# Will this change to a Trainium2 kernel pass its check?

The kernel runs 3 model parts in a row (internlm, longf, tinymoe) on the 8 cores of one Trainium2 chip. It is written with Tile and Bass and kept as a source tree under src/, which a build step joins into one file. The check builds it, runs it in the instruction-level simulator with the race detector on, and compares the outputs with a reference. The source before the change passes.

## The change

~~~diff
--- a/src/internlm/loads.py
+++ b/src/internlm/loads.py
@@ -17,11 +17,11 @@
     yield x[0]
     yield from projection_loads(k, plan, 0, (1, 2))
     yield x[1]
+    yield from projection_loads(k, plan, 1, (1, 2))
     yield from angle_loads(k, plan, 0)
-    yield from projection_loads(k, plan, 1, (1, 2))
+    yield x[2]
     yield from projection_loads(k, plan, 0, (0,))
     yield from projection_loads(k, plan, 1, (0,))
-    yield x[2]
     yield from angle_loads(k, plan, 1)
     yield from x[3:]
 def output_loads(k, plan, core):
--- a/src/internlm/plan.py
+++ b/src/internlm/plan.py
@@ -7,12 +7,11 @@
         a = k.arena
         tiles = range(TILES)
         self.x = [a.sbuf("x", [P, WIDTH], BF16, C + 4096 * i, "load-attn1") for i in tiles]
-        size, at, self.w = STEPS // CHUNKS, C + 20_480, []
-        for c in range(CHUNKS):
-            self.w.append([])
-            for name, width in WEIGHTS:
-                self.w[c].append(a.sbuf(name, [P, size, width], BF16, at, "load-attn1"))
-                at += size * width * 2
+        s, self.w = k.area(C + 20_480, C + 36_864), [[None] * len(WEIGHTS) for _ in range(CHUNKS)]
+        for w in (1, 2, 0):
+            for c in range(CHUNKS):
+                name, width = WEIGHTS[w]
+                self.w[c][w] = s.take(name, [P, STEPS // CHUNKS, width], BF16, "load-attn1" if w else "load-attn2")
         self.xT = Ring(a, "xT", [P, STEPS, P], BF16, A, 2, "attn1")
         s = k.area(GATHERED, D + 36_864)
         self.near_parts = {i: s.take("near_parts", [P, READ], BF16, "load-attn2") for i in tiles if i}
@@ -22,7 +21,7 @@
         self.y_near = {i: s.take("y_near", [P, READ], BF16, "load-attn2") for i in tiles if i}
         self.y_rows = {i: s.take("y_rows", [ROWS, READ], BF16, "attn1-ffn2") for i in tiles if i}
         self.x_rows = s.take("x_rows", [OWN, WIDTH], BF16, "load-crit2")
-        self.first_xT = a.sbuf("first_xT", [P, STEPS, P], BF16, s.at, "attn1")
+        self.first_xT = a.sbuf("first_xT", [P, STEPS, P], BF16, s.at, "attn1-attn2")
         self.y_far = s.take("y_far", [OWN, FAR], BF16, "crit2-moe")
         self.y_first = s.take("y_first", [ROWS, READ], BF16, "crit2-moe")
         self.far = k.nc.dram_tensor("far", [CORES, OWN, FAR], BF16)
--- a/src/score.py
+++ b/src/score.py
@@ -20,6 +20,8 @@
 flip_query = step("flip_query")
 weigh = step("weigh")
 flip_weights = step("flip_weights")
+begin_weights = step("begin_weights")
+end_weights = step("end_weights")
 mix = step("mix")
 near_part = step("near_part")
 near_sum = step("near_sum")
@@ -67,23 +69,24 @@
 load_lower = step("load_lower")
 INTERNLM = (
     spread_gain(), wake(20), scale(0), flip(0), stats(0), load_w_o(), load_biases(), load_rows(), load_lift(1),
-    kv(0, 0), scale(1), flip(1), stats(1), scale(2), kv(0, 1), turn_key(), load_heads(), late_consts(),
-    kv(1, 0), flip(2), kv(1, 1), flip_key(), q(1, 0), stats(2), q(1, 1), scale(3), turn(1), stats(3),
-    kv(2, 0), flip(3), kv(2, 1), flip_heads(1), q(2, 0), weigh(1), q(2, 1), scale(4), turn(2),
-    kv(3, 0), flip_weights(1), kv(3, 1), flip_heads(2), mix(1), q(3, 0), weigh(2), near_part(1), q(3, 1), turn(3), stats(4),
-    flip(4), flip_weights(2), kv(4, 0), flip_heads(3), mix(2), weigh(3), kv(4, 1), near_part(2), near_sum(1), q(4, 0), q(4, 1),
-    flip_weights(3), turn(4), mix(3), q(0, 0), near_part(3), q(0, 1), mark(1), load_lift(0, after=1), load_lower(0),
+    kv(0, 0), scale(1), flip(1), stats(1), kv(0, 1), turn_key(), scale(2), load_heads(),
+    kv(1, 0), kv(1, 1), flip_key(), flip(2), stats(2), q(1, 0), q(1, 1), scale(3), turn(1),
+    kv(2, 0), flip(3), stats(3), kv(2, 1), flip_heads(1), q(2, 0), weigh(1), q(2, 1), scale(4), turn(2), late_consts(),
+    kv(3, 0), flip_weights(1), kv(3, 1), flip_heads(2), mix(1), q(3, 0), weigh(2), q(3, 1), turn(3), near_part(1), stats(4),
+    flip(4), flip_weights(2), kv(4, 0), flip_heads(3), mix(2), weigh(3), kv(4, 1), near_part(2), q(4, 0), q(4, 1),
+    flip_weights(3), turn(4), mix(3), flip_heads(4), near_part(3),
 )
 CROSSING = (
-    turn_query(), near_sum(2), near_consts(), flip_heads(4), flip_query(), weigh(4), flip2(0), project2(0), near_sum(3), flip_heads2(0),
-    flip_weights(4), weigh(0), flip2(1), mix(4), project2(1), near_part(4), flip_heads2(1), flip2(2), project2(2), flip_heads2(2),
+    near_sum(1), near_sum(2), near_sum(3), mark_sent(1), load_lift(0, 0, after=1), near_consts(), flip2(0), project2(0), flip2(1),
+    flip_heads2(0), project2(1), flip_heads2(1), begin_weights(4), flip2(2), project2(2), end_weights(4), flip_heads2(2),
 )
 LONGF = (
-    near_attend(0), near(0), near_attend(1), flip_weights(0), far_part(1), near_attend(2), near_attend(3), mix(0),
-    flip_rows(), weigh2(0), near_sum(4),
-    near(1), far_part(2), near(2), near(3), near(4), near(5), near(6),
-    far_part(3), weigh2(1), flip2(3), project2(3), load_small(),
-    near(7), mark_sent(3), load_lift(2, after=3), flip_heads2(3), far_part(4), far_part(0), load_own(), widen_gain(),
+    near_attend(0), near(0), near_attend(1), flip_weights(4), q(0, 0), near_attend(2), mix(4), near_attend(3), mark_sent(2),
+    load_lift(0, 1, after=2), load_lower(0),
+    near_part(4), q(0, 1), turn_query(), flip_rows(), flip_query(), far_part(1), weigh(0),
+    near(1), near(2), far_part(2), near_sum(4), near(3), near(4), near(5), near(6),
+    flip_weights(0), mix(0), far_part(3), flip2(3), project2(3), load_small(),
+    near(7), mark_sent(3), load_lift(2, after=3), flip_heads2(3), far_part(4), far_part(0), weigh2(0), weigh2(1), load_own(), widen_gain(),
 )
 TINYMOE = (
     flip3(), far_sum(), links(), flip_weights2(0), mix2(0), weigh2(2), flip_weights2(1), lift(0, 0), mix2(1), lift(0, 1),
~~~

## Review

The diff moves tiles in plan.py, reorders loads and score.py, and adds the steps begin_weights, end_weights and mark_sent(1). Where are these steps, first_xT and load-attn2 defined and used across src/?

~~~text
$ grep -rnE 'begin_weights|end_weights|def mark|mark_sent|first_xT|load-attn2|attn1-attn2|def area|def take|def step|load_lift|flip_weights\b' src
src/tinymoe/pipeline.py:10:    def step(self, k, plan, x, before, sums):
src/score.py:6:def step(name):
src/score.py:22:flip_weights = step("flip_weights")
src/score.py:48:mark_sent = step("mark_sent")
src/score.py:66:load_lift = step("load_lift")
src/score.py:69:    spread_gain(), wake(20), scale(0), flip(0), stats(0), load_w_o(), load_biases(), load_rows(), load_lift(1),
src/score.py:73:    kv(3, 0), flip_weights(1), kv(3, 1), flip_heads(2), mix(1), q(3, 0), weigh(2), near_part(1), q(3, 1), turn(3), stats(4),
src/score.py:74:    flip(4), flip_weights(2), kv(4, 0), flip_heads(3), mix(2), weigh(3), kv(4, 1), near_part(2), near_sum(1), q(4, 0), q(4, 1),
src/score.py:75:    flip_weights(3), turn(4), mix(3), q(0, 0), near_part(3), q(0, 1), mark(1), load_lift(0, after=1), load_lower(0),
src/score.py:79:    flip_weights(4), weigh(0), flip2(1), mix(4), project2(1), near_part(4), flip_heads2(1), flip2(2), project2(2), flip_heads2(2),
src/score.py:82:    near_attend(0), near(0), near_attend(1), flip_weights(0), far_part(1), near_attend(2), near_attend(3), mix(0),
src/score.py:86:    near(7), mark_sent(3), load_lift(2, after=3), flip_heads2(3), far_part(4), far_part(0), load_own(), widen_gain(),
src/score.py:91:    weigh2(3), mix2(2), lift(0, 2), lift(0, 3), flip_weights2(3), mix2(3), own(0), load_lower(1), load_lift(3),
src/score.py:93:    spread_norm(0), spread_norm(1), lower(0), lift(2, 0), lift(2, 1), own(1), lift(2, 2), lift(2, 3), own(2), mark_sent(6),
src/score.py:94:    load_lift(4, after=6), load_lower(3), load_lower(4), gate(2), lower(1), expert(3), own_lift(0), own_lift(1), own_lift(2),
src/schedule.py:74:            "begin_weights": lambda i: attention1.begin_weights(k, p, i),
src/schedule.py:75:            "end_weights": lambda i: attention1.end_weights(k, p, i),
src/schedule.py:76:            "flip_weights": lambda i: attention1.flip_weights(k, p, i),
src/schedule.py:106:            lambda: attention2.flip_weights(k, p, group),
src/schedule.py:121:            "mark_sent": lambda n: k.marks.pass_by(k.nc.gpsimd, n),
src/schedule.py:138:            "flip_weights2": lambda j: attention2.flip_weights(k, p, tile(j)),
src/schedule.py:155:        def step(x):
src/schedule.py:173:            "load_lift": lambda x, *which: self.load(loads3.lift_loads(k, p, x, which or (0, 1))),
src/internlm/tokens.py:21:    xT = plan.flipped[i] = plan.xT.take() if i else plan.first_xT
src/internlm/plan.py:18:        self.near_parts = {i: s.take("near_parts", [P, READ], BF16, "load-attn2") for i in tiles if i}
src/internlm/plan.py:22:        self.y_near = {i: s.take("y_near", [P, READ], BF16, "load-attn2") for i in tiles if i}
src/internlm/plan.py:25:        self.first_xT = a.sbuf("first_xT", [P, STEPS, P], BF16, s.at, "attn1")
src/internlm/plan.py:30:        self.near_part = Ring(a, "near_part", [P, READ], BF16, B + 33_792, 2, "attn1-attn2")
src/internlm/plan.py:50:        self.mix = k.area(X_OWN, Y_ALL).ring("mix", [P, QUERIES, P], BF16, TILES, "attn1-attn2")
src/internlm/attention.py:16:def begin_weights(k, plan, i):
src/internlm/attention.py:22:def end_weights(k, plan, i):
src/internlm/attention.py:25:    begin_weights(k, plan, i)
src/internlm/attention.py:26:    end_weights(k, plan, i)
src/internlm/attention.py:27:def flip_weights(k, plan, i):
src/common/arena.py:45:    def take(self, name, shape, dtype, life):
src/common/arena.py:52:    def take(self, name, shape, dtype):
src/common/arena.py:61:    def take(self):
src/common/program.py:28:    def area(self, start=CONSTANTS_END, end=END):
src/longf/plan.py:9:        self.w_qkv = s.take("w2_qkv", [P, STEPS, QKV], BF16, "load-attn2")
src/longf/attention.py:41:def flip_weights(k, plan, group):
~~~

The grep showed the step table in src/schedule.py, where mark_sent(n) passes marks on gpsimd, first_xT taken in tokens.py:21, and begin_weights and end_weights at attention.py:16 and 22. What do the step names do in schedule.py, and how are loads and after= handled?

~~~text
$ cat -n src/schedule.py | sed -n '20,98p'
20	from src.tinymoe import experts as experts3
21	from src.tinymoe import loads as loads3
22	from src.tinymoe import output as output3
23	from src.tinymoe import tokens as tokens3
24	from src.tinymoe.pipeline import Pipeline
25	from src.tinymoe.plan import Plan as Plan3
26	LATER_SENDS = 8
27	class Schedule:
28	    def __init__(self, k):
29	        self.k = k
30	        self.one, self.two, self.three = Plan1(k), Plan2(k), Plan3(k)
31	        self.links = ExitStack()
32	        self.link = self.mark = None
33	        self.steps = self.internlm() | self.longf() | self.tinymoe()
34	    def connect(self, outs, sends, stream=None, spare=0):
35	        self.links.close()
36	        self.link = self.links.enter_context(exchange(self.k.tc, outs, sends, stream, spare))
37	    def play(self, steps):
38	        for step in steps:
39	            self.mark = step.after
40	            self.steps[step.name](*step.numbers)
41	    def load(self, loads):
42	        self.k.stream.load(loads, self.mark)
43	    def begin(self):
44	        self.load(loads1.first_loads(self.k, self.one))
45	        self.core, self.pool_core = self.k.nc.sync.partition_id(), self.k.nc.gpsimd.partition_id()
46	        one, two = self.one, self.two
47	        arrivals = (*one.near_parts.values(), *one.y_near.values(), *one.far_parts, two.near_mix_all, two.near_parts, two.near_out_rows)
48	        self.connect([t[:] for t in arrivals], len(arrivals), spare=LATER_SENDS)
49	    def internlm(self):
50	        k, p = self.k, self.one
51	        def kv(i, c):
52	            if c == 0:
53	                qkv1.open_bank(k, p, i)
54	            qkv1.project(k, p, i, c, (1, 2), c == 0, (i, c) == (0, 1))
55	        def q(i, c):
56	            if (i, c) == (0, 0):
57	                qkv1.open_bank(k, p, i)
58	            qkv1.project(k, p, i, c, (0,), (i, c) == (0, 0), c == 1)
59	        return {
60	            "load_w_o": lambda: self.load(loads1.output_loads(k, p, self.core)),
61	            "stats": lambda i: tokens1.statistics(k, p, i),
62	            "flip": lambda i: tokens1.flip_tokens(k, p, i),
63	            "spread_gain": lambda: tokens1.spread_gain(k, p),
64	            "scale": lambda i: tokens1.scale_tokens(k, p, i),
65	            "kv": kv,
66	            "q": q,
67	            "turn": lambda i: qkv1.turn_heads(k, p, i),
68	            "turn_key": lambda: qkv1.turn_heads(k, p, 0, qkv1.KEY),
69	            "turn_query": lambda: qkv1.turn_heads(k, p, 0, qkv1.QUERY),
70	            "flip_key": lambda: qkv1.flip_heads(k, p, 0, qkv1.KEY),
71	            "flip_query": lambda: qkv1.flip_heads(k, p, 0, qkv1.QUERY),
72	            "flip_heads": lambda i: qkv1.flip_heads(k, p, i),
73	            "weigh": lambda i: attention1.weigh(k, p, i),
74	            "begin_weights": lambda i: attention1.begin_weights(k, p, i),
75	            "end_weights": lambda i: attention1.end_weights(k, p, i),
76	            "flip_weights": lambda i: attention1.flip_weights(k, p, i),
77	            "mix": lambda i: attention1.mix_values(k, p, i),
78	            "near_part": lambda i: output1.near_part(k, self.link, p, i),
79	            "near_sum": lambda i: output1.near_sum(k, self.link, p, i),
80	            "far_part": lambda i: output1.far_part(k, self.link, p, i),
81	            "far_sum": lambda: output1.far_sum(k, p),
82	            "send_far": lambda: output1.send_far(self.link, p),
83	            "store_near": lambda *tiles: output1.store_near(k, p, tiles),
84	            "store_far": lambda: output1.store_far(k, self.link, p),
85	        }
86	    def longf(self):
87	        k, p = self.k, self.two
88	        def last_links():
89	            arrivals = (p.mix_all, p.midT_all, *p.parts, self.three.parts, self.three.y_all)
90	            self.connect([*(t[:] for t in arrivals), self.one.far[:, :, :], self.one.first[:, :, :]], 8, "last")
91	        group = attention2.near_group()
92	        tile = attention2.tile_group
93	        near_steps = (
94	            lambda: near.begin_projection(k, p, self.one),
95	            lambda: near.end_projection(k, p),
96	            lambda: near.norm_mid(k, p),
97	            lambda: near.flip_mid(k, p),
98	            lambda: near.lift(k, p),
~~~

The same grep placed mark_sent at schedule.py:121 and load_lift at 173, so the rest of that table is needed too. What do mark_sent, mark and the load steps do in lines 99 to 178?

~~~text
$ cat -n src/schedule.py | sed -n '99,178p'
99	            lambda: near.begin_lower(k, p),
100	            lambda: near.lower(k, self.link, p),
101	            lambda: near.sum_parts(k, self.link, p),
102	        )
103	        near_attention = (
104	            lambda: attention2.score_heads(k, p, group),
105	            lambda: attention2.soften(k, p, group),
106	            lambda: attention2.flip_weights(k, p, group),
107	            lambda: (attention2.mix_values(k, p, group, p.near_mix[:]), attention2.gather_near(self.link, p)),
108	        )
109	        own_steps = (
110	            lambda: attention2.scatter_own(self.link, p),
111	            lambda: own.project(k, p),
112	            lambda: own.gather_mid(k, self.link, p),
113	            lambda: own.scatter_parts(self.link, p, 0),
114	            lambda: own.scatter_parts(self.link, p, 1),
115	            lambda: own.add(k, p),
116	            lambda: own.finish(k, p),
117	            lambda: own.send(self.link, p),
118	        )
119	        return {
120	            "mark": lambda n: k.marks.pass_by(k.nc.tensor, n),
121	            "mark_sent": lambda n: k.marks.pass_by(k.nc.gpsimd, n),
122	            "hold_sends": lambda n: k.marks.hold_sends(n),
123	            "late_consts": lambda: k.consts.late(),
124	            "wake": lambda n: keep_warm(k.nc, k.flips.take("warm", [P, P], F32)[:], k.consts.ident[:], n),
125	            "warm": lambda n, bank=0: keep_warm(k.nc, k.arena.psum("warm", [P, 512], F32, bank)[:], p.w_o[:, 0, 0:512], 2 * n),
126	            "near_consts": lambda: near.constants(k, p),
127	            "flip_rows": lambda: params2.flip_rows(k, p),
128	            "spread_norm": lambda n: own.spread_norm(k, p, n),
129	            "flip2": lambda j: tokens2.flip_tokens(k, p, self.one, j),
130	            "project2": lambda j: qkv2.project(k, p, j),
131	            "flip_heads2": lambda j: qkv2.flip_heads(k, p, j),
132	            "links": last_links,
133	            "load_heads": lambda: self.load(loads2.head_loads(k, p, self.pool_core)),
134	            "load_biases": lambda: self.load(loads2.bias_loads(k, p, self.core)),
135	            "load_rows": lambda: self.load(loads2.row_loads(k, p)),
136	            "load_own": lambda: loads2.load_own_rows(k, p, self.one),
137	            "weigh2": lambda j: attention2.weigh(k, p, tile(j)),
138	            "flip_weights2": lambda j: attention2.flip_weights(k, p, tile(j)),
139	            "mix2": lambda j: attention2.mix_values(k, p, tile(j), attention2.owned(p, j)),
140	            "near_attend": lambda n: near_attention[n](),
141	            "near": lambda n: near_steps[n](),
142	            "own": lambda n: own_steps[n](),
143	            "own_lift": lambda f: own.lift(k, p, f),
144	            "own_lower": lambda s: own.lower(k, p, s),
145	        }
146	    def tinymoe(self):
147	        k, p = self.k, self.three
148	        sums, hidden = {}, {}
149	        def lift(x, *quarters):
150	            for quarter in quarters or range(4):
151	                experts3.lift(k, p, x, quarter, sums.setdefault(x, []))
152	        def gate(x):
153	            hidden[x] = experts3.gate(k, p, x, sums[x])
154	        pipeline = Pipeline(k.tc)
155	        def step(x):
156	            hidden[x] = pipeline.step(k, p, x, hidden[x - 1], self.sums)
157	        def lower(x):
158	            if x == 0:
159	                self.sums = experts3.output_banks(k)
160	            experts3.lower(k, p, x, hidden[x], self.sums)
161	        last_steps = (
162	            lambda: (output3.partial(k, p, self.sums), output3.scatter(self.link, p)),
163	            lambda: output3.finish(k, self.link, p),
164	            lambda: self.link.collect(
165	                [self.two.landed, p.landed],
166	                lambda: (own.store_output(k, self.two), output3.store(k, p)),
167	                ENGINE.SP,
168	                ENGINE.Activation,
169	            ),
170	        )
171	        return {
172	            "load_small": lambda: self.load(loads3.small_loads(k, p)),
173	            "load_lift": lambda x, *which: self.load(loads3.lift_loads(k, p, x, which or (0, 1))),
174	            "load_lower": lambda x: self.load(loads3.lower_loads(k, p, x)),
175	            "widen_gain": lambda: k.nc.scalar.copy(p.gain[:], p.gain_raw[:]),
176	            "flip3": lambda: tokens3.flip_tokens(k, p, self.two),
177	            "scales": lambda: tokens3.scales(k, p),
178	            "factors": lambda: tokens3.factors(k, p),
~~~

Schedule.py showed q(0,0) opening a bank at line 57 via qkv1.open_bank, mark at 120 on the tensor queue and mark_sent at 121 on gpsimd. The diff moves q(0,*) and turn_query into LONGF. Which PSUM ring do open_bank and project in src/internlm/qkv.py take?

~~~text
$ cat -n src/internlm/qkv.py | sed -n '1,75p'
1	from src.common.evac import copy, scaled
2	from src.common.pe import flip
3	from src.common.types import ALU, BF16, F32, P
4	from src.internlm.config import CHUNKS, HEAD, QKV, QUERIES, STEPS, TURNED, WEIGHTS
5	QUERY, KEY = range(QUERIES), range(QUERIES, TURNED)
6	SIZE = STEPS // CHUNKS
7	def spot(weight):
8	    at = sum(width for _, width in WEIGHTS[:weight])
9	    return slice(at, at + WEIGHTS[weight][1])
10	def open_bank(k, plan, i):
11	    plan.projected[i] = k.heads.take("qkv", [P, QKV], F32)
12	def project(k, plan, i, chunk, weights, start, stop):
13	    out, xT = plan.projected[i], plan.flipped[i]
14	    for n in range(SIZE):
15	        for w in weights:
16	            first, last = (n, w) == (0, weights[0]), (n, w) == (SIZE - 1, weights[-1])
17	            rhs = plan.w[chunk][w][:, n, :]
18	            lhsT = xT[:, chunk * SIZE + n, :]
19	            k.nc.tensor.matmul(out[:, spot(w)], lhsT=lhsT, rhs=rhs, start=start and first, stop=stop and last, skip_group_check=True)
20	def turn_heads(k, plan, i, heads=range(TURNED)):
21	    nc, count, some = k.nc, len(heads), slice(heads[0], heads[-1] + 1)
22	    root, qkv = plan.root[:, i : i + 1], plan.projected[i]
23	    raw, part, qk = plan.raw.take(), plan.part.take(), plan.qk.take()
24	    wide = qkv[:, heads[0] * HEAD : (heads[-1] + 1) * HEAD]
25	    scaled(nc, "act", raw[:, some].rearrange("t h e -> t (h e)"), wide, root)
26	    if heads[-1] == KEY[0]:
27	        scaled(nc, "act", plan.v[:, i, :], qkv[:, TURNED * HEAD :], root)
28	    views = (raw[:, some], part[:, 0, some], part[:, 1, some], qk[:, some])
29	    pairs, straight, crossed, out = (t.rearrange("t h (two e) -> t h two e", two=2) for t in views)
30	    cos, sin = plan.angles_of(i)
31	    cos = cos.unsqueeze(1).unsqueeze(1).to_broadcast([P, count, 2, HEAD // 2])
32	    sin = sin.unsqueeze(1).to_broadcast([P, count, HEAD // 2])
33	    nc.vector.tensor_tensor(straight, pairs, cos, ALU.mult)
34	    for half in range(2):
35	        nc.vector.tensor_tensor(crossed[:, :, half, :], pairs[:, :, 1 - half, :], sin, ALU.mult)
36	    for half, op in enumerate((ALU.subtract, ALU.add)):
37	        nc.vector.tensor_tensor(out[:, :, half, :], straight[:, :, half, :], crossed[:, :, half, :], op)
38	    plan.heads[i] = qk
39	def flip_heads(k, plan, i, heads=range(TURNED)):
40	    bank = k.flips.take("flip", [P, len(heads), P], BF16)
41	    flip(k.nc, bank, [plan.heads[i][:, h, :] for h in heads], k.consts.ident)
42	    copy(k.nc, "dve", plan.qkT[:, i, heads[0] : heads[-1] + 1], bank[:])
~~~

qkv.py lines 10-11 take a slot of k.heads, held from q(0,0) until turn_query reads it. Which other steps take k.heads, k.flips or other rings and banks of program.py?

~~~text
$ grep -rnE 'k\.heads|k\.flips|self\.(heads|flips) =|\.psum\(|PsumRing|self\.[a-z_]+ = .*Ring|scores\.take|k\.[a-z]+\.take|k\.marks|pass_by|hold_sends' src
src/tinymoe/tokens.py:10:        bank, mine = k.flips.take("flip", [P, SOURCE_STEPS // 2, TOKENS], BF16), range(b, SOURCE_STEPS, 2)
src/tinymoe/tokens.py:21:    total = k.sums.take("squares", [TOKENS, 1], F32)
src/tinymoe/tokens.py:32:    root = k.sums.take("root", [P, TOKENS], F32)
src/tinymoe/tokens.py:35:    factor = k.sums.take("factor", [P, EXPERTS, TOKENS], F32)
src/tinymoe/experts.py:5:    return [k.lifts.take("lift", [P, HIDDEN_STEPS, TOKENS], F32) for _ in range(count)]
src/tinymoe/experts.py:41:    return [k.arena.psum("down3", [TOKENS, BANK_COLUMNS], F32, bank) for bank in (1, 6, 7)][: WIDTH // BANK_COLUMNS]
src/score.py:49:hold_sends = step("hold_sends")
src/schedule.py:120:            "mark": lambda n: k.marks.pass_by(k.nc.tensor, n),
src/schedule.py:121:            "mark_sent": lambda n: k.marks.pass_by(k.nc.gpsimd, n),
src/schedule.py:122:            "hold_sends": lambda n: k.marks.hold_sends(n),
src/schedule.py:124:            "wake": lambda n: keep_warm(k.nc, k.flips.take("warm", [P, P], F32)[:], k.consts.ident[:], n),
src/schedule.py:125:            "warm": lambda n, bank=0: keep_warm(k.nc, k.arena.psum("warm", [P, 512], F32, bank)[:], p.w_o[:, 0, 0:512], 2 * n),
src/internlm/tokens.py:10:        columns, bank = slice(n * size, (n + 1) * size), k.spread.take("gain", [P, size], F32)
src/internlm/tokens.py:24:        bank = k.flips.take("flip", [P, HALF, P], BF16)
src/internlm/output.py:26:        sums(k, k.flips, plan, [i], columns, [plan.near_parts[i][:, columns]], plan.y_rows[i][:, columns], engine)
src/internlm/plan.py:30:        self.near_part = Ring(a, "near_part", [P, READ], BF16, B + 33_792, 2, "attn1-attn2")
src/internlm/plan.py:31:        self.far_part = Ring(a, "far_part", [P, WIDTH], BF16, B + 25_600, 2, "proj1-attn2")
src/internlm/plan.py:32:        self.junk = Ring(a, "junk", [P, WIDTH], BF16, A + 24_576, 1, "load-attn1")
src/internlm/plan.py:33:        self.xg = Ring(a, "xg", [P, WIDTH], BF16, A + 28_672, 2, "load-attn1")
src/internlm/attention.py:31:        bank = k.turns.take("turn", [P, count, P], BF16)
src/internlm/attention.py:36:    out = k.mixes.take("mix", [HEAD, QUERIES, P], F32)
src/internlm/qkv.py:11:    plan.projected[i] = k.heads.take("qkv", [P, QKV], F32)
src/internlm/qkv.py:40:    bank = k.flips.take("flip", [P, len(heads), P], BF16)
src/common/arena.py:55:        return self.arena.psum(name, shape, dtype, bank)
src/common/order.py:4:    def pass_by(self, engine, n):
src/common/order.py:9:    def hold_sends(self, n):
src/common/program.py:13:        self.flips = Banks(self.arena, [0, 1])
src/common/program.py:19:        self.heads = Banks(self.arena, [6, 7])
src/longf/params.py:8:    bank = k.flips.take("flip", [P, BLOCKS, 8], BF16)
src/longf/tokens.py:9:    bank = k.flips.take("flip", [P, STEPS, P], BF16)
src/longf/near.py:21:    return [k.near.take(name, [count, HALF], F32) for _ in range(2)]
src/longf/near.py:40:        bank = k.flips.take("flip", [P, STEPS // 2, NEAR], BF16)
src/longf/near.py:47:    bank = k.sums.take("near_hidden", [P, HIDDEN_STEPS, NEAR], F32)
src/longf/own.py:10:    out = k.lone.take("out2", [P, HALF], F32)
src/longf/own.py:19:    bank = k.lone.take("flip", [P, BLOCKS, P], BF16)
src/longf/own.py:28:    out = k.sums.take("spread", [P, HALF], F32)
src/longf/own.py:34:    bank = k.own.take("hidden2", [P, TOKENS], F32)
src/longf/own.py:38:    bank = k.own.take("down2", [P, TOKENS], F32)
src/longf/own.py:53:    bank = k.lone.take("rows", [P, BLOCKS, P], F32)
src/longf/attention.py:23:    out = k.scores.take("score2", [group.count, width], F32)
(44 lines in all)
~~~

The diff calls k.area and schedule.py calls k.stream.load and k.marks; the first grep placed area at program.py:28 and take at arena.py:45 to 61. What do the rings and areas in src/common/program.py hold?

~~~text
$ cat -n src/common/program.py | sed -n '1,60p'
1	from src.common.arena import END, SMALL, Area, Arena, Banks
2	from src.common.consts import Consts
3	from src.common.order import Marks
4	from src.common.stream import Stream
5	CONSTANTS_END = SMALL + 1376
6	class Program:
7	    def __init__(self, tc, ins, outs, stack):
8	        self.tc, self.nc, self.ins, self.outs = tc, tc.nc, ins, outs
9	        self.arena = Arena(tc, stack)
10	        self.consts = Consts(self.nc, Area(self.arena, SMALL, CONSTANTS_END))
11	        self.marks = Marks(tc)
12	        self.stream = Stream(tc, self.marks)
13	        self.flips = Banks(self.arena, [0, 1])
14	        self.spread = Banks(self.arena, [2, 3, 4, 5])
15	        self.pairs = Banks(self.arena, [2, 3])
16	        self.wide = Banks(self.arena, [2, 3, 4, 5], width=2)
17	        self.turns = Banks(self.arena, [5, 4])
18	        self.mixes = Banks(self.arena, [5])
19	        self.heads = Banks(self.arena, [6, 7])
20	        self.parts = Banks(self.arena, [4, 5])
21	        self.far = Banks(self.arena, [6, 7])
22	        self.near = Banks(self.arena, [2, 3])
23	        self.scores = Banks(self.arena, [4, 5, 0, 1, 4, 5, 4, 5, 4, 5])
24	        self.sums = Banks(self.arena, [6, 7])
25	        self.lifts = Banks(self.arena, [2, 3, 4, 5])
26	        self.lone = Banks(self.arena, [0])
27	        self.own = Banks(self.arena, [0, 4, 5])
28	    def area(self, start=CONSTANTS_END, end=END):
29	        return Area(self.arena, start, end)
~~~

The first grep placed take at arena.py:45, 52 and 61, and the diff places the moved weights with takes from an area. What does the lifetime string on a tile mean?

~~~text
$ cat -n src/common/arena.py | sed -n '1,75p'
1	from math import prod
2	from src.common.types import BYTES
3	SLOT = 36_864
4	A, B, C, D = (n * SLOT for n in range(4))
5	SMALL = 4 * SLOT
6	END = 212_800
7	BANK = 2048
8	PHASES = ("load", "attn1", "proj1", "attn2", "crit2", "ffn2", "moe", "moe2", "out")
9	def size_of(shape, dtype):
10	    return -(-prod(shape[1:]) * BYTES[dtype] // 32) * 32
11	class Arena:
12	    def __init__(self, tc, stack):
13	        self.pool = stack.enter_context(tc.sbuf_pool(name="arena", bufs=1))
14	        self.banks = stack.enter_context(tc.psum_pool(name="banks", bufs=1))
15	        self.spots = []
16	        self.count = 0
17	    def fresh(self, name):
18	        self.count += 1
19	        return f"{name}_{self.count}"
20	    def claim(self, name, at, size, life):
21	        first, last = (PHASES.index(x) for x in (life.split("-") * 2)[:2])
22	        assert at % 32 == 0 and at + size <= END, (name, at, size)
23	        for other, lo, hi, since, until in self.spots:
24	            clash = at < hi and lo < at + size and first <= until and since <= last
25	            assert not clash, f"{name} and {other} share bytes"
26	        self.spots.append((name, at, at + size, first, last))
27	    def put(self, name, shape, dtype, at):
28	        label = self.fresh(name)
29	        return self.pool.tile(list(shape), dtype, name=label, tag=label, offset=at)
30	    def sbuf(self, name, shape, dtype, at, life):
31	        self.claim(name, at, size_of(shape, dtype), life)
32	        return self.put(name, shape, dtype, at)
33	    def psum(self, name, shape, dtype, bank):
34	        assert bank + -(-prod(shape[1:]) * BYTES[dtype] // BANK) <= 8, name
35	        label = self.fresh(name)
36	        return self.banks.tile(list(shape), dtype, name=label, tag=label, offset=bank * BANK)
37	class Area:
38	    def __init__(self, arena, start, end):
39	        self.arena, self.at, self.end = arena, start, end
40	    def _room(self, name, shape, dtype, count=1):
41	        at = self.at
42	        self.at += size_of(shape, dtype) * count
43	        assert self.at <= self.end, f"{name} ends at {self.at}, past {self.end}"
44	        return at
45	    def take(self, name, shape, dtype, life):
46	        return self.arena.sbuf(name, shape, dtype, self._room(name, shape, dtype), life)
47	    def ring(self, name, shape, dtype, count, life):
48	        return Ring(self.arena, name, shape, dtype, self._room(name, shape, dtype, count), count, life)
49	class Banks:
50	    def __init__(self, arena, banks, width=1):
51	        self.arena, self.places, self.turn = arena, banks[::width], 0
52	    def take(self, name, shape, dtype):
53	        bank = self.places[self.turn % len(self.places)]
54	        self.turn += 1
55	        return self.arena.psum(name, shape, dtype, bank)
56	class Ring:
57	    def __init__(self, arena, name, shape, dtype, at, count, life):
58	        self.arena, self.name, self.shape, self.dtype, self.at, self.count, self.turn = arena, name, list(shape), dtype, at, count, 0
59	        self.size = size_of(shape, dtype)
60	        arena.claim(name, at, self.size * count, life)
61	    def take(self):
62	        at = self.at + self.size * (self.turn % self.count)
63	        self.turn += 1
64	        return self.arena.put(self.name, self.shape, self.dtype, at)
~~~

program.py lines 13-27 gave fixed banks: near and pairs share 2 and 3, heads, far and sums share 6 and 7, and scores walks 4, 5, 0, 1. Arena shows PSUM has no lifetime assertion. Hazards to check: banks that may be held from near(0) on, from q(0,0) to turn_query, and from begin_weights(4) on. Which banks do weigh, flip_weights and mix of internlm attention take?

~~~text
$ cat -n src/internlm/attention.py | sed -n '1,60p'
1	from src.common.evac import copy
2	from src.common.pe import chain, flip
3	from src.common.softmax import exponents, normalize
4	from src.common.types import BF16, F32, P
5	from src.internlm.config import HEAD, QUERIES, SCALE, TILES
6	BANK_TILES = 4
7	def score(k, plan, i, g):
8	    ring = k.pairs if i < BANK_TILES else k.wide
9	    out = ring.take("score", [P, i + 1, P], F32)
10	    query, keys = plan.qkT[:, i, g, :], plan.qkT[:, :, QUERIES, :]
11	    for first in range(0, i + 1, BANK_TILES):
12	        last = min(first + BANK_TILES, i + 1)
13	        k.nc.tensor.matmul(out[:, first:last, :], lhsT=query, rhs=keys[:, first:last, :], start=True, stop=last <= i)
14	    chain(k.nc, out[:, i, :], [(k.consts.ident[:], k.consts.upto[:])], start=False)
15	    return out
16	def begin_weights(k, plan, i):
17	    scores = [score(k, plan, i, g)[:].rearrange("t j r -> t (j r)") for g in range(QUERIES)]
18	    tiles = plan.weighted[i] = [plan.weights.take() for _ in range(QUERIES)]
19	    flat = [t[:].rearrange("t j r -> t (j r)")[:, : (i + 1) * P] for t in tiles]
20	    plan.scored[i] = flat, plan.small.take()[:]
21	    exponents(k.nc, flat, scores, SCALE, plan.scored[i][1])
22	def end_weights(k, plan, i):
23	    normalize(k.nc, *plan.scored[i])
24	def weigh(k, plan, i):
25	    begin_weights(k, plan, i)
26	    end_weights(k, plan, i)
27	def flip_weights(k, plan, i):
28	    count = i + 1
29	    turned = plan.weightsT.take()
30	    for g, engine in enumerate(("dve", "act")):
31	        bank = k.turns.take("turn", [P, count, P], BF16)
32	        flip(k.nc, bank, [plan.weighted[i][g][:, j, :] for j in range(count)], k.consts.ident)
33	        copy(k.nc, engine, turned[:, :count, g, :], bank[:])
34	    plan.weighted[i] = turned
35	def mix_values(k, plan, i):
36	    out = k.mixes.take("mix", [HEAD, QUERIES, P], F32)
37	    chain(k.nc, out[:], [(plan.v[:, j, :], plan.weighted[i][:, j]) for j in range(i + 1)])
38	    plan.mixed[i] = plan.mix.take()
39	    copy(k.nc, "act", plan.mixed[i][:], out[:])
~~~

program.py showed scores as a ten-entry walk over banks 4, 5, 0, 1, and the bank grep pointed to src/longf/attention.py:23 as its taker. weigh2(0) now falls after far_part(0), next to weigh2(1). Which banks does each scoring take, and where are they read?

~~~text
$ cat -n src/longf/attention.py | sed -n '1,75p'
1	from dataclasses import dataclass
2	from src.common.evac import copy
3	from src.common.pe import chain, flip
4	from src.common.softmax import softmax
5	from src.common.types import BF16, CORES, F32, P
6	from src.longf.config import HEAD, HEADS, NEAR, NEAR_TILES, SCALE, TILES
7	@dataclass(frozen=True)
8	class Group:
9	    queries: slice
10	    count: int
11	    keys: range
12	def near_group():
13	    return Group(slice(1, 2 * NEAR, 2), NEAR, range(NEAR_TILES))
14	def tile_group(j):
15	    return Group(slice(j * P, (j + 1) * P), P, range(max(0, j - 1), min(TILES, j + 2)))
16	def masks(k, plan, group):
17	    if group.count == NEAR:
18	        return [(0, plan.near_mask)]
19	    own = group.queries.start // P
20	    return [(n * P, k.consts.since if key < own else k.consts.upto) for n, key in enumerate(group.keys) if key != own]
21	def score(k, plan, group, h):
22	    width = len(group.keys) * P
23	    out = k.scores.take("score2", [group.count, width], F32)
24	    mine = slice(h * HEAD, (h + 1) * HEAD)
25	    keys = plan.qkT[mine, 1, group.keys[0] * P : (group.keys[-1] + 1) * P]
26	    k.nc.tensor.matmul(out[:], lhsT=plan.qkT[mine, 0, group.queries], rhs=keys, start=True, stop=False)
27	    adds = masks(k, plan, group)
28	    for last, (at, mask) in enumerate(adds, 1):
29	        pair = (k.consts.ident[: group.count, : group.count], mask[:])
30	        chain(k.nc, out[:, at : at + mask.shape[-1]], [pair], start=False, stop=last == len(adds))
31	    return out
32	def score_heads(k, plan, group):
33	    plan.scored[group] = [score(k, plan, group, h)[:] for h in range(HEADS)]
34	def soften(k, plan, group):
35	    tiles = plan.weighted[group] = [plan.weights.take() for _ in range(HEADS)]
36	    flat = [t[: group.count].rearrange("t j r -> t (j r)")[:, : len(group.keys) * P] for t in tiles]
37	    softmax(k.nc, flat, plan.scored[group], SCALE, plan.small.take()[: group.count])
38	def weigh(k, plan, group):
39	    score_heads(k, plan, group)
40	    soften(k, plan, group)
41	def flip_weights(k, plan, group):
42	    turned = []
43	    for h, engine in enumerate(("dve", "act")):
44	        bank = k.flips.take("flip", [P, len(group.keys), group.count], BF16)
45	        weights = plan.weighted[group][h]
46	        flip(k.nc, bank, [weights[: group.count, n, :] for n in range(len(group.keys))], k.consts.ident)
47	        turned.append(plan.weightsT.take())
48	        copy(k.nc, engine, turned[h][:, : len(group.keys), : group.count], bank[:])
49	    plan.weighted[group] = turned
50	def mix_values(k, plan, group, out):
51	    sums = k.sums.take("mix2", [P, group.count], F32)
52	    for h in range(HEADS):
53	        at = 2 * HEADS * HEAD + h * HEAD
54	        turned = plan.weighted[group][h]
55	        pairs = [(plan.qkv[:, key, at : at + HEAD], turned[:, n, : group.count]) for n, key in enumerate(group.keys)]
56	        chain(k.nc, sums[h * HEAD : (h + 1) * HEAD, :], pairs)
57	    copy(k.nc, "act", out, sums[:] if group.count == NEAR else sums[:].rearrange("e (s t) -> e s t", s=CORES))
58	def owned(plan, j):
59	    return plan.mix[:].rearrange("e (s j t) -> e s j t", s=CORES, j=TILES)[:, :, j, :]
60	def gather_near(link, plan):
61	    link.gather(plan.near_mix_all[:], plan.near_mix[:], "R e t -> S e R t")
62	def scatter_own(link, plan):
63	    link.scatter(plan.mix_all[:], plan.mix[:], "R e (S t) -> S e R t")
~~~

attention.py line 8 gives weigh(0) the pairs banks 2 and 3, now between near(0) and near(1), and longf line 51 takes a sums bank between q(0,0) and turn_query. The ring grep was cut at 40 of 44 lines. Which takers of heads, sums, pairs, wide, near, parts and far does src/ hold in full?

~~~text
$ grep -rnE 'k\.(heads|sums|pairs|wide|near|parts|far|lone|own)\b' src
src/tinymoe/tokens.py:21:    total = k.sums.take("squares", [TOKENS, 1], F32)
src/tinymoe/tokens.py:32:    root = k.sums.take("root", [P, TOKENS], F32)
src/tinymoe/tokens.py:35:    factor = k.sums.take("factor", [P, EXPERTS, TOKENS], F32)
src/internlm/output.py:22:        share(k, k.parts, plan, i, columns, part[:, columns], engine)
src/internlm/output.py:34:        share(k, k.parts, plan, i, columns, out, ("act", "dve")[n % 2])
src/internlm/output.py:41:        sums(k, k.far, plan, tiles, columns, landings, out, ("act", "dve")[n % 2])
src/internlm/output.py:43:        sums(k, k.far, plan, [0], columns, [plan.far_parts[0][:, columns]], plan.y_first[:, columns], engine)
src/internlm/attention.py:8:    ring = k.pairs if i < BANK_TILES else k.wide
src/internlm/qkv.py:11:    plan.projected[i] = k.heads.take("qkv", [P, QKV], F32)
src/longf/near.py:21:    return [k.near.take(name, [count, HALF], F32) for _ in range(2)]
src/longf/near.py:47:    bank = k.sums.take("near_hidden", [P, HIDDEN_STEPS, NEAR], F32)
src/longf/own.py:10:    out = k.lone.take("out2", [P, HALF], F32)
src/longf/own.py:19:    bank = k.lone.take("flip", [P, BLOCKS, P], BF16)
src/longf/own.py:28:    out = k.sums.take("spread", [P, HALF], F32)
src/longf/own.py:34:    bank = k.own.take("hidden2", [P, TOKENS], F32)
src/longf/own.py:38:    bank = k.own.take("down2", [P, TOKENS], F32)
src/longf/own.py:53:    bank = k.lone.take("rows", [P, BLOCKS, P], F32)
src/longf/attention.py:51:    sums = k.sums.take("mix2", [P, group.count], F32)
src/longf/qkv.py:7:    out = k.sums.take("qkv2", [P, QKV], F32)
~~~

The earlier ring grep pointed to src/longf/near.py lines 21 and 47 as taking k.near twice and then k.sums. Are the two k.near tiles taken in near(0) still written or read in near(1), so that weigh(0) would lie in their banks?

~~~text
$ cat -n src/longf/near.py | sed -n '1,70p'
1	from src.common import rows
2	from src.common.consts import MASKED, keep
3	from src.common.evac import copy
4	from src.common.norms import row_stats, scale_and_shift, standardize
5	from src.common.pe import chain, cut, flip
6	from src.common.types import ALU, BF16, F32, FN, P
7	from src.longf.config import EPS, HALF, HIDDEN_STEPS, NEAR, NEAR_OWN, ROW_DOWN, ROW_O, ROWS, STEPS, WIDTH, WINDOW, WORKERS
8	from src.longf.params import norm_of
9	from src.longf.tokens import rows_of
10	HALVES = (slice(0, HALF), slice(HALF, WIDTH))
11	def constants(k, plan):
12	    nc = k.nc
13	    for n, pick in enumerate(plan.picks):
14	        nc.gpsimd.memset(pick[:], 1.0)
15	        keep(nc, pick[:], -2, ALU.is_equal, n * P - 1, 1, 0.0)
16	    nc.gpsimd.memset(plan.near_mask[:], 0.0)
17	    keep(nc, plan.near_mask[:], 1, ALU.is_ge, WINDOW - 1, -2, MASKED)
18	    keep(nc, plan.near_mask[:], -1, ALU.is_ge, WINDOW + 1, 2, MASKED)
19	    k.consts.spread_owners(plan.near_owners[:])
20	def half_tiles(k, name, count=NEAR):
21	    return [k.near.take(name, [count, HALF], F32) for _ in range(2)]
22	def wide_chain(k, out, pairs, start, stop, halves=(0, 1)):
23	    for h in halves:
24	        chain(k.nc, out[h][:], [(lhsT, rhs[:, HALVES[h]]) for lhsT, rhs in pairs], start=start, stop=stop)
25	def begin_projection(k, plan, before):
26	    out = plan.near_out = half_tiles(k, "near_out")
27	    bias = (k.consts.row(ROW_O, ROWS, NEAR), plan.rows[:])
28	    wide_chain(k, out, [bias, *((pick[:], rows_of(before, n)) for n, pick in enumerate(plan.picks))], True, False)
29	def end_projection(k, plan):
30	    wide_chain(k, plan.near_out, [(plan.near_mix_all[:, r, :], plan.w_o[:, r, :]) for r in range(WORKERS)], False, True)
31	def norm_rows(k, plan, out, sums):
32	    count, halves = out.shape[0], [t[:] for t in sums]
33	    scratch = plan.scratch.take()[:count]
34	    row_stats(k.nc, scratch[:, 12:14], halves, scratch[:, 0:12])
35	    standardize(k.nc, [out[:, half] for half in HALVES], halves, scratch[:, 12:14], EPS, scratch[:, 14:17], k.consts.half[:count, :])
36	def norm_mid(k, plan):
37	    norm_rows(k, plan, plan.near_wide[:], plan.near_out)
38	def flip_mid(k, plan):
39	    for h, engine in enumerate(("act", "dve")):
40	        bank = k.flips.take("flip", [P, STEPS // 2, NEAR], BF16)
41	        flip(k.nc, bank, cut(plan.near_wide[:, HALVES[h]]), k.consts.ident)
42	        for n in range(STEPS // 2):
43	            s = h * STEPS // 2 + n
44	            gain, bias = norm_of(plan, "a", s)
45	            scale_and_shift(k.nc, engine, plan.near_midT[:, s, :], bank[:, n, :], gain, bias)
46	def lift(k, plan):
47	    bank = k.sums.take("near_hidden", [P, HIDDEN_STEPS, NEAR], F32)
48	    ones = k.consts.ident[0:HIDDEN_STEPS, 0:HIDDEN_STEPS].unsqueeze(2).to_broadcast([HIDDEN_STEPS, HIDDEN_STEPS, NEAR])
49	    k.nc.tensor.matmul(bank[:], lhsT=plan.b_up[:], rhs=ones, start=True, stop=False)
50	    for f in range(HIDDEN_STEPS):
51	        pairs = [(plan.w_up[:, s, f * P : (f + 1) * P], plan.near_midT[:, s, :]) for s in range(STEPS)]
52	        chain(k.nc, bank[:, f, :], pairs, start=False, stop=f == HIDDEN_STEPS - 1)
53	    k.nc.scalar.activation(plan.near_hidden[:], bank[:], FN.Gelu_apprx_tanh)
54	def begin_lower(k, plan):
55	    out = plan.near_down = half_tiles(k, "near_down")
56	    wide_chain(k, out, [(k.consts.row(ROW_DOWN, ROWS, NEAR, k.consts.eighth), plan.rows[:])], True, False)
57	    for s in range(STEPS):
58	        h, n = divmod(s, STEPS // 2)
59	        chain(k.nc, out[h][:, n * P : (n + 1) * P], [(plan.near_midT[:, s, :], k.consts.eighth[:])], start=False, stop=False)
60	def lower(k, link, plan):
61	    pairs = [(plan.near_hidden[:, f, :], plan.w_down[:, f, :]) for f in range(HIDDEN_STEPS)]
62	    for h, engine in enumerate(("act", "dve")):
63	        wide_chain(k, plan.near_down, pairs, False, True, [h])
64	        copy(k.nc, engine, plan.near_part[:, HALVES[h]], plan.near_down[h][:])
65	    rows.scatter(link, plan.near_parts[:], plan.near_part[:])
66	def sum_parts(k, link, plan):
67	    out = half_tiles(k, "near_sum", NEAR_OWN)
68	    wide_chain(k, out, [(plan.near_owners[:], plan.near_parts[:])], True, True)
69	    norm_rows(k, plan, plan.near_rows[:], out)
70	    rows.gather(link, plan.near_out_rows[:], plan.near_rows[:])
~~~

near_out, taken at near.py:26, is written at line 30 and read at 37, after weigh(0) takes banks 2 and 3. qkv.py:7 adds three sums takes, putting near_attend(3) in bank 7, likely with q(0,0). How do the docs say Tile treats an older tile used after another takes its fixed offset: wait cycle, or bad read?

~~~text
$ grep -rnE 'overlap|releas|deadlock|offset=|same (bytes|address|bank)|stale|another tensor|tile slot|cycle of' docs
(library or docs, not printed)
~~~

The docs lines did not show how Tile treats an older tile whose fixed offset was taken; SKILL.md:167 names offset= for a kernel short of SBUF or PSUM while some of its tiles are not live at once. The near_out overlap on banks 2 and 3 is established from source lines; its form, likely a wait cycle, remains an inference. Does the check report deadlock?

## Verdict

1. The change moves weigh(0) from CROSSING, before near(0), to LONGF between near(0) and near(1), and q(0,*) and turn_query to after project2(2) and near(0).
2. near.py:26 takes two k.near tiles, banks 2 and 3 (program.py:22). near.py:30 accumulates into them in near(1), and line 37 reads them in near(2).
3. internlm/attention.py:8-9 gives weigh(0) two k.pairs tiles, also banks 2 and 3 (program.py:15). The old list kept them apart by order. Now near_out is live on both sides of them. arena.py:33-36 asserts no PSUM lifetime.
4. Second overlap: q(0,0) is the sixth heads take after five kv takes, so bank 7 (program.py:19). project2(0), (1), (2) take sums at longf/qkv.py:7, banks 6, 7, 6, so near_attend(3), longf/attention.py:51, takes bank 7. qkv.py:19 accumulates there in q(0,1) and line 25 reads it in turn_query afterwards.
5. begin_weights(4) takes banks 2-5 and exponents consumes them at attention.py:21, before near(0); this is likely harmless, though softmax was not opened.
6. Not opened and left open: loads.py and plan.py byte placement, later users of the weight and angle bytes, and the marks.
7. The heaviest risk is steps 3 and 4: each new tile likely waits for the old tile's last use, which stands later on the same queue or depends on it, so the waits close a cycle. A bad read is the alternative; the docs lines did not decide it.

Forecast: deadlock.

## The check

~~~text
tile_stack_internlm_longf_tinymoe.py: 40 modules, 1521 lines
E   concourse.bass_interp.DeadlockException: Deadlock detected!
E   Tile mix2_252_1198 (needed by I-1199, InstMatmult from src/common/pe.py:6) is waiting for a slot of tag 'mix2_252' (without tag= or offset=, a tile's tag is its name) of pool 'banks' (bufs=1); live tiles on the bytes of that tag's free slots: qkv_245_1169.
E   If tiles on the same bytes must be live at the same time, give one of them other bytes, for example with offset= or a larger ring window.
Core 0 deadlocked waiting for tile slot mix2_252_1198 (space=PSUM, bytes=262144, tag=Some("mix2_252_banks_100")) in I-1199
(cores stuck: [0]; every core's waits and its program are in check.log)
1 failed
~~~

## Finding the cause

The run answered that the check ends in a deadlock: mix2_252 needs the bytes of the live tile qkv_245, both in bank 7 by the heads and sums counts. What does check.log say is waiting, and does it name near_out, score or q instructions behind it?

~~~text
$ grep -rnE 'mix2_252|qkv_245|near_out|score_|waiting|stuck|PSUM' check.log
2:Core 0, ins I-1200, InstMatmult from src/common/pe.py:6 deadlocked waiting for instruction I-1199, InstMatmult from src/common/pe.py:6 to start in instruction I-1200
3:Core 0, ins I-1201, InstMatmult from src/common/pe.py:6 deadlocked waiting for instruction I-1200, InstMatmult from src/common/pe.py:6 to start in instruction I-1201
4:Core 0, ins I-1202, InstMatmult from src/common/pe.py:6 deadlocked waiting for instruction I-1201, InstMatmult from src/common/pe.py:6 to start in instruction I-1202
5:Core 0, ins I-1203, InstMatmult from src/common/pe.py:6 deadlocked waiting for instruction I-1201, InstMatmult from src/common/pe.py:6 to start in instruction I-1203
6:Core 0, ins I-1203, InstMatmult from src/common/pe.py:6 deadlocked waiting for instruction I-1202, InstMatmult from src/common/pe.py:6 to start in instruction I-1203
7:Core 0, ins I-1204, InstMatmult from src/common/pe.py:6 deadlocked waiting for instruction I-1201, InstMatmult from src/common/pe.py:6 to start in instruction I-1204
8:Core 0, ins I-1204, InstMatmult from src/common/pe.py:6 deadlocked waiting for instruction I-1203, InstMatmult from src/common/pe.py:6 to start in instruction I-1204
9:Core 0, ins I-1205, InstTensorCopy from src/common/evac.py:4 deadlocked waiting for instruction I-1201, InstMatmult from src/common/pe.py:6 to complete in instruction I-1205
10:Core 0, ins I-1205, InstTensorCopy from src/common/evac.py:4 deadlocked waiting for instruction I-1204, InstMatmult from src/common/pe.py:6 to complete in instruction I-1205
11:Core 0, ins I-1206, InstRemoteDMABroadcastHostgenTriggerAnt from src/common/exchange.py:10 deadlocked waiting for instruction I-1205, InstTensorCopy from src/common/evac.py:4 to complete in instruction I-1206
12:Core 0, ins I-1207, InstRemoteWaitInc from src/common/exchange.py:11 deadlocked waiting for instruction I-1206, InstRemoteDMABroadcastHostgenTriggerAnt from src/common/exchange.py:10 to complete in instruction I-1207
13:Core 0, ins I-1208, InstNoOp from src/common/order.py:6 deadlocked waiting for instruction I-1207, InstRemoteWaitInc from src/common/exchange.py:11 to start in instruction I-1208
14:Core 0, ins I-1224, InstMatmult from src/common/pe.py:6 deadlocked waiting for instruction I-1204, InstMatmult from src/common/pe.py:6 to start in instruction I-1224
15:Core 0, ins I-1225, InstMatmult from src/common/pe.py:6 deadlocked waiting for instruction I-1224, InstMatmult from src/common/pe.py:6 to start in instruction I-1225
16:Core 0, ins I-1226, InstTensorCopy from src/common/evac.py:4 deadlocked waiting for instruction I-1225, InstMatmult from src/common/pe.py:6 to complete in instruction I-1226
17:Core 0, ins I-1226, InstTensorCopy from src/common/evac.py:4 deadlocked waiting for instruction I-1205, InstTensorCopy from src/common/evac.py:4 to start in instruction I-1226
[cut]
~~~

The message names a wait between longf's mix2 and internlm's qkv tile; both follow from the step list in src/score.py. In which order do the steps of lines 68 to 96 now stand?

~~~text
$ cat -n src/score.py | sed -n '66,104p'
66	expert = step("expert")
67	finish = step("finish")
68	load_lift = step("load_lift")
69	load_lower = step("load_lower")
70	INTERNLM = (
71	    spread_gain(), wake(20), scale(0), flip(0), stats(0), load_w_o(), load_biases(), load_rows(), load_lift(1),
72	    kv(0, 0), scale(1), flip(1), stats(1), kv(0, 1), turn_key(), scale(2), load_heads(),
73	    kv(1, 0), kv(1, 1), flip_key(), flip(2), stats(2), q(1, 0), q(1, 1), scale(3), turn(1),
74	    kv(2, 0), flip(3), stats(3), kv(2, 1), flip_heads(1), q(2, 0), weigh(1), q(2, 1), scale(4), turn(2), late_consts(),
75	    kv(3, 0), flip_weights(1), kv(3, 1), flip_heads(2), mix(1), q(3, 0), weigh(2), q(3, 1), turn(3), near_part(1), stats(4),
76	    flip(4), flip_weights(2), kv(4, 0), flip_heads(3), mix(2), weigh(3), kv(4, 1), near_part(2), q(4, 0), q(4, 1),
77	    flip_weights(3), turn(4), mix(3), flip_heads(4), near_part(3),
78	)
79	CROSSING = (
80	    near_sum(1), near_sum(2), near_sum(3), mark_sent(1), load_lift(0, 0, after=1), near_consts(), flip2(0), project2(0), flip2(1),
81	    flip_heads2(0), project2(1), flip_heads2(1), begin_weights(4), flip2(2), project2(2), end_weights(4), flip_heads2(2),
82	)
83	LONGF = (
84	    near_attend(0), near(0), near_attend(1), flip_weights(4), q(0, 0), near_attend(2), mix(4), near_attend(3), mark_sent(2),
85	    load_lift(0, 1, after=2), load_lower(0),
86	    near_part(4), q(0, 1), turn_query(), flip_rows(), flip_query(), far_part(1), weigh(0),
87	    near(1), near(2), far_part(2), near_sum(4), near(3), near(4), near(5), near(6),
88	    flip_weights(0), mix(0), far_part(3), flip2(3), project2(3), load_small(),
89	    near(7), mark_sent(3), load_lift(2, after=3), flip_heads2(3), far_part(4), far_part(0), weigh2(0), weigh2(1), load_own(), widen_gain(),
90	)
91	TINYMOE = (
92	    flip3(), far_sum(), links(), flip_weights2(0), mix2(0), weigh2(2), flip_weights2(1), lift(0, 0), mix2(1), lift(0, 1),
93	    flip_weights2(2),
94	    weigh2(3), mix2(2), lift(0, 2), lift(0, 3), flip_weights2(3), mix2(3), own(0), load_lower(1), load_lift(3),
95	    load_lower(2), lift(1, 0), scales(), send_far(), lift(1, 1), lift(1, 2), factors(), gate(0), lift(1, 3), gate(1),
96	    spread_norm(0), spread_norm(1), lower(0), lift(2, 0), lift(2, 1), own(1), lift(2, 2), lift(2, 3), own(2), mark_sent(6),
97	    load_lift(4, after=6), load_lower(3), load_lower(4), gate(2), lower(1), expert(3), own_lift(0), own_lift(1), own_lift(2),
98	    own_lower(0), own_lower(1), own_lower(2), own(3), own_lower(3), own_lower(4), own_lower(5), own(4),
99	    store_near(1, 2, 3, 4), store_far(), expert(4), own(5), lower(4), finish(0), own(6), own(7), finish(1), finish(2),
100	)
~~~

Steps 3 and 4 of the verdict rest on bank rings of program.py, and near_part(4) and far_part(1) now stand between near(0) and near(1). Which banks do share and sums in src/internlm/output.py use, and what do they depend on?

~~~text
$ cat -n src/internlm/output.py | sed -n '1,60p'
1	from src.common import rows
2	from src.common.evac import copy
3	from src.common.first import on_first
4	from src.common.pe import chain
5	from src.common.types import CORES, ENGINE, F32, P
6	from src.internlm.config import BANK, FAR, OWN, QUERIES, READ, ROWS, TILES, WIDTH
7	NEAR = rows.columns(0, READ, READ // 2)
8	def share(k, banks, plan, i, columns, out, engine):
9	    bank = banks.take("share", [P, columns.stop - columns.start], F32)
10	    chain(k.nc, bank[:], [(plan.mixed[i][:, g, :], plan.w_o[:, g, columns]) for g in range(QUERIES)])
11	    copy(k.nc, engine, out, bank[:])
12	def sums(k, banks, plan, tiles, columns, landings, out, engine):
13	    count = len(tiles) * ROWS
14	    bank = banks.take("sums", [count, columns.stop - columns.start], F32)
15	    mine = k.consts.ident[:OWN, tiles[0] * ROWS : tiles[0] * ROWS + count]
16	    shares = [(k.consts.owners(n, len(tiles)), landing) for n, landing in enumerate(landings)]
17	    chain(k.nc, bank[:], [(mine, plan.x_rows[:, columns]), *shares])
18	    copy(k.nc, engine, out, bank[:])
19	def near_part(k, link, plan, i):
20	    part = plan.near_part.take()
21	    for columns, engine in zip(NEAR, ("act", "dve")):
22	        share(k, k.parts, plan, i, columns, part[:, columns], engine)
23	    rows.scatter(link, plan.near_parts[i][:], part[:])
24	def near_sum(k, link, plan, i):
25	    for columns, engine in zip(NEAR, ("act", "dve")):
26	        sums(k, k.flips, plan, [i], columns, [plan.near_parts[i][:, columns]], plan.y_rows[i][:, columns], engine)
27	    rows.gather(link, plan.y_near[i][:], plan.y_rows[i][:])
28	def first_far(i):
29	    return READ if i else 0
30	def far_part(k, link, plan, i):
31	    first, part = first_far(i), plan.far_part.take()
32	    for n, columns in enumerate(rows.columns(first, WIDTH, BANK)):
33	        out = part[:, columns.start - first : columns.stop - first]
34	        share(k, k.parts, plan, i, columns, out, ("act", "dve")[n % 2])
35	    rows.scatter(link, plan.far_parts[i][:], part[:, : WIDTH - first])
36	def far_sum(k, plan):
37	    tiles = range(TILES)
38	    for n, columns in enumerate(rows.columns(READ, WIDTH, BANK)):
39	        landings = [plan.far_parts[i][:, columns.start - first_far(i) : columns.stop - first_far(i)] for i in tiles]
40	        out = plan.y_far[:, columns.start - READ : columns.stop - READ]
41	        sums(k, k.far, plan, tiles, columns, landings, out, ("act", "dve")[n % 2])
42	    for columns, engine in zip(NEAR, ("act", "dve")):
43	        sums(k, k.far, plan, [0], columns, [plan.far_parts[0][:, columns]], plan.y_first[:, columns], engine)
44	def send_far(link, plan):
45	    pairs = [(lambda rank: plan.far[rank, :, :], plan.y_far[:]), (lambda rank: plan.first[rank, :, :], plan.y_first[:])]
46	    plan.landed = link.to_first([plan.far[:, :, :], plan.first[:, :, :]], pairs)
47	def store_near(k, plan, tiles):
48	    def store():
49	        for i in tiles:
50	            k.nc.sync.dma_start(out=k.outs[0][i * P : (i + 1) * P, 0:READ], in_=plan.y_near[i][:])
51	    on_first(k.tc, store)
52	def store_far(k, link, plan):
53	    out, queue = k.outs[0], k.nc.sync
54	    def put(i, columns, own, others):
55	        tile = out[i * P : (i + 1) * P, columns]
56	        queue.dma_start(out=tile[0:ROWS, :], in_=own)
57	        queue.dma_start(out=tile[ROWS:, :].rearrange("(r t) c -> r t c", t=ROWS), in_=others)
58	    def store():
59	        for i in range(TILES):
60	            mine = slice(i * ROWS, (i + 1) * ROWS)
~~~

The log shows tensor matmuls that wait for I-1199, a mix2 matmul, to start; by the step list the matmuls of q(0,1) come later, and qkv_245 is last read in turn_query, by the act engine (qkv.py:25). Do other instructions wait for a tile slot, and does near_out_ appear there?

~~~text
$ grep -rnE 'slot of tag|deadlocked waiting for tile|near_out_[0-9]|live tiles|attention.py:13' check.log
184:Core 0, ins I-1286, InstMatmult from src/internlm/attention.py:13 deadlocked waiting for instruction I-1269, InstTensorCopy from src/common/evac.py:6 to complete in instruction I-1286
185:Core 0, ins I-1286, InstMatmult from src/internlm/attention.py:13 deadlocked waiting for instruction I-1281, InstMatmult from src/common/pe.py:6 to start in instruction I-1286
186:Core 0, ins I-1287, InstMatmult from src/common/pe.py:6 deadlocked waiting for instruction I-1286, InstMatmult from src/internlm/attention.py:13 to start in instruction I-1287
187:Core 0, ins I-1289, InstMatmult from src/internlm/attention.py:13 deadlocked waiting for instruction I-1269, InstTensorCopy from src/common/evac.py:6 to complete in instruction I-1289
188:Core 0, ins I-1289, InstMatmult from src/internlm/attention.py:13 deadlocked waiting for instruction I-1287, InstMatmult from src/common/pe.py:6 to start in instruction I-1289
189:Core 0, ins I-1290, InstMatmult from src/common/pe.py:6 deadlocked waiting for instruction I-1289, InstMatmult from src/internlm/attention.py:13 to start in instruction I-1290
190:Core 0, ins I-1294, InstTensorReduce from src/common/softmax.py:5 deadlocked waiting for instruction I-1286, InstMatmult from src/internlm/attention.py:13 to complete in instruction I-1294
195:Core 0, ins I-1296, InstActivation from src/common/softmax.py:7 deadlocked waiting for instruction I-1286, InstMatmult from src/internlm/attention.py:13 to complete in instruction I-1296
199:Core 0, ins I-1297, InstTensorReduce from src/common/softmax.py:5 deadlocked waiting for instruction I-1289, InstMatmult from src/internlm/attention.py:13 to complete in instruction I-1297
204:Core 0, ins I-1299, InstActivation from src/common/softmax.py:7 deadlocked waiting for instruction I-1289, InstMatmult from src/internlm/attention.py:13 to complete in instruction I-1299
417:Core 0, ins I-1387, InstMatmult from src/common/pe.py:6 deadlocked waiting for instruction I-1286, InstMatmult from src/internlm/attention.py:13 to start in instruction I-1387
420:Core 0, ins I-1388, InstMatmult from src/common/pe.py:6 deadlocked waiting for instruction I-1289, InstMatmult from src/internlm/attention.py:13 to start in instruction I-1388
4538:Core 0, ins I-3701, BassTilePoolBoundary (release boundary of pool banks) from src/main.py:10 deadlocked waiting for instruction I-1289, InstMatmult from src/internlm/attention.py:13 to complete in instruction I-3701
4707:Core 0, ins I-3701, BassTilePoolBoundary (release boundary of pool banks) from src/main.py:10 deadlocked waiting for instruction I-1286, InstMatmult from src/internlm/attention.py:13 to complete in instruction I-3701
5445:Core 0, ins I-3702, BassTilePoolBoundary (release boundary of pool arena) from src/main.py:10 deadlocked waiting for instruction I-1289, InstMatmult from src/internlm/attention.py:13 to complete in instruction I-3702
[cut]
~~~

score.py lines 84-85 put mark_sent(2) and load_lift(0, 1) and load_lower(0) before q(0,1), which still reads the query weights. How does the stream of stream.py hold those loads, and on which queue?

~~~text
$ grep -rnE '.*' src/common/stream.py
1:from dataclasses import dataclass
2:from itertools import cycle, groupby
3:from typing import Any
4:@dataclass(frozen=True)
5:class Load:
6:    tile: Any
7:    out: Any
8:    src: Any
9:    queue: str = "sync"
10:class Stream:
11:    def __init__(self, tc, marks, ring=12, soft=3):
12:        self.tc, self.nc, self.marks, self.count = tc, tc.nc, marks, 0
13:        self.hard = cycle([tc.alloc_semaphore(f"stream_{n}") for n in range(ring)])
14:        self.soft = cycle([tc.alloc_semaphore(f"soft_{n}") for n in range(soft)])
15:    def load(self, loads, mark=None):
16:        for _, group in groupby(loads, key=lambda load: id(load.tile)):
17:            group = [(next(self.soft if load.queue == "gpsimd" else self.hard), load) for load in group]
18:            self.count += 1
19:            with self.tc.tile_critical(name=f"load_{self.count}", done={(sem, 16): [load.tile] for sem, load in group}):
20:                if mark is not None:
21:                    self.marks.hold(getattr(self.nc, group[0][1].queue), mark)
22:                for sem, load in group:
23:                    getattr(self.nc, load.queue).dma_start(out=load.out, in_=load.src).then_inc(sem, 16)
~~~

schedule.py lines 172-174 send load_lift and load_lower to loads3 with a plan of tinymoe, likely on bytes that the diff moved. Which tiles does the tinymoe plan give for lift and lower?

~~~text
$ grep -rnE 'sbuf\(|\.take\(|\.ring\(|area\(|Ring\(' src/tinymoe/plan.py
18:            self.gate.append(a.sbuf("gate", [P, STEPS, HIDDEN], BF16, lift, lift_life))
19:            self.up.append(a.sbuf("up", [P, STEPS, HIDDEN], BF16, lift + MATRIX, lift_life))
20:            self.down.append(a.sbuf("down", [P, HIDDEN_STEPS, WIDTH], BF16, lower, lower_life))
21:        s = k.area(WORK + 2048, WORK_END - 1760)
22:        self.gated = s.ring("gated", [P, HIDDEN_STEPS, TOKENS], F32, 2, "moe-moe2")
23:        self.lifted = s.ring("lifted", [P, HIDDEN_STEPS, TOKENS], F32, 2, "moe-moe2")
24:        self.hT = s.take("hT", [P, STEPS, TOKENS], BF16, "moe-moe2")
25:        self.root = s.take("root3", [P, TOKENS], F32, "moe-moe2")
26:        self.factor = s.take("factor", [P, EXPERTS, TOKENS], F32, "moe-moe2")
28:        d = k.area(D + 3520, GATHERED)
29:        self.scale = d.take("scale3", [TOKENS, 1], F32, "moe")
30:        self.high = d.take("high", [TOKENS, 1], BF16, "moe")
31:        self.low = d.take("low", [TOKENS, 1], F32, "moe")
32:        self.scales = d.take("scales", [TOKENS, 2, TOKENS], BF16, "moe")
33:        self.yT = d.take("yT", [P, source, TOKENS], BF16, "moe-moe2")
34:        self.squares = d.take("squares", [P, source, TOKENS], BF16, "moe")
35:        self.hidden = k.area(D, D + 1536).ring("hidden3", [P, HIDDEN_STEPS, TOKENS], BF16, 2, "moe-moe2")
36:        self.gain_raw = s.take("gain3", [P, STEPS // 2, 2], BF16, "attn2-moe2")
37:        self.gain = s.take("gain3_wide", [P, STEPS // 2, 2], F32, "attn2-moe2")
38:        self.gates = s.take("gates", [TOKENS, EXPERTS], BF16, "attn2-moe2")
39:        s = k.area(GATHERED, GATHERED + 10_240)
40:        self.parts = s.take("parts3", [TOKENS, CORES, COLUMNS], BF16, "ffn2-out")
41:        self.y_all = s.take("y3_all", [TOKENS, CORES, COLUMNS], BF16, "ffn2-out")
42:        self.total = s.take("total3", [TOKENS, COLUMNS], BF16, "ffn2-out")
43:        self.part = a.sbuf("part3", [TOKENS, WIDTH], BF16, C, "moe2-out")
~~~

The log named one slot wait, mix2_252, and showed weigh(0) at attention.py:13 queued behind it; near_out was not printed. Tinymoe plan lines 18-20 place the gate, up and down tiles. Which bytes and lives do lift and lower have for expert 0, given the moved query weights?

~~~text
$ cat -n src/tinymoe/plan.py | sed -n '1,22p'
1	from src.common.arena import A, B, C, D
2	from src.common.memory import GATHERED, WORK, WORK_END
3	from src.common.types import BF16, CORES, F32, P
4	from src.tinymoe.config import COLUMNS, EXPERTS, HIDDEN, HIDDEN_STEPS, SOURCE_WIDTH, STEPS, TOKENS, WIDTH
5	MATRIX = 12_288
6	PLACES = (
7	    (A, "proj1-moe", A + 2 * MATRIX, "attn2-moe"),
8	    (B, "load-moe", B + 2 * MATRIX, "crit2-moe"),
9	    (C + MATRIX, "ffn2-moe", C, "moe"),
10	    (A, "moe2", A + 2 * MATRIX, "moe2"),
11	    (B, "moe2", B + 2 * MATRIX, "moe2"),
12	)
13	class Plan:
14	    def __init__(self, k):
15	        a = k.arena
16	        self.gate, self.up, self.down = [], [], []
17	        for lift, lift_life, lower, lower_life in PLACES:
18	            self.gate.append(a.sbuf("gate", [P, STEPS, HIDDEN], BF16, lift, lift_life))
19	            self.up.append(a.sbuf("up", [P, STEPS, HIDDEN], BF16, lift + MATRIX, lift_life))
20	            self.down.append(a.sbuf("down", [P, HIDDEN_STEPS, WIDTH], BF16, lower, lower_life))
21	        s = k.area(WORK + 2048, WORK_END - 1760)
22	        self.gated = s.ring("gated", [P, HIDDEN_STEPS, TOKENS], F32, 2, "moe-moe2")
~~~

stream.py lines 20-21 hold a marked load on its queue through marks.hold. Log line 13 names order.py:6 for the mark that follows near_attend(3). How does order.py count marks, and can mark_sent(1) and mark_sent(2) close a wait cycle with the loads?

~~~text
$ cat -n src/common/order.py | sed -n '1,20p'
1	class Marks:
2	    def __init__(self, tc):
3	        self.tc, self.sems = tc, {}
4	    def pass_by(self, engine, n):
5	        self.sems[n] = self.tc.alloc_semaphore(f"mark_{n}")
6	        engine.nop().then_inc(self.sems[n], 1)
7	    def hold(self, queue, n):
8	        queue.wait_ge(self.sems[n], 1)
9	    def hold_sends(self, n):
10	        with self.tc.tile_critical(name=f"hold_{n}", done={}):
11	            self.hold(self.tc.nc.gpsimd, n)
~~~

order.py gives each mark its own semaphore, counted once, and lift(0) lies in A while the query weights lie in C. Moving weigh(0) past near(1) and near(2) touches the weights and small rings. Which bytes and lives do those have in internlm/plan.py?

~~~text
$ cat -n src/internlm/plan.py | sed -n '5,70p'
5	class Plan:
6	    def __init__(self, k):
7	        a = k.arena
8	        tiles = range(TILES)
9	        self.x = [a.sbuf("x", [P, WIDTH], BF16, C + 4096 * i, "load-attn1") for i in tiles]
10	        s, self.w = k.area(C + 20_480, C + 36_864), [[None] * len(WEIGHTS) for _ in range(CHUNKS)]
11	        for w in (1, 2, 0):
12	            for c in range(CHUNKS):
13	                name, width = WEIGHTS[w]
14	                self.w[c][w] = s.take(name, [P, STEPS // CHUNKS, width], BF16, "load-attn1" if w else "load-attn2")
15	        self.xT = Ring(a, "xT", [P, STEPS, P], BF16, A, 2, "attn1")
16	        s = k.area(GATHERED, D + 36_864)
17	        self.near_parts = {i: s.take("near_parts", [P, READ], BF16, "load-attn2") for i in tiles if i}
18	        self.far_parts = [s.take("far_parts", [P, FAR if i else WIDTH], BF16, "load-crit2") for i in tiles]
19	        self.w_o = s.take("w_o", [P, QUERIES, WIDTH], BF16, "load-crit2")
20	        s = k.area(Y_ALL, Y_ALL + 20_480)
21	        self.y_near = {i: s.take("y_near", [P, READ], BF16, "load-attn2") for i in tiles if i}
22	        self.y_rows = {i: s.take("y_rows", [ROWS, READ], BF16, "attn1-ffn2") for i in tiles if i}
23	        self.x_rows = s.take("x_rows", [OWN, WIDTH], BF16, "load-crit2")
24	        self.first_xT = a.sbuf("first_xT", [P, STEPS, P], BF16, s.at, "attn1-attn2")
25	        self.y_far = s.take("y_far", [OWN, FAR], BF16, "crit2-moe")
26	        self.y_first = s.take("y_first", [ROWS, READ], BF16, "crit2-moe")
27	        self.far = k.nc.dram_tensor("far", [CORES, OWN, FAR], BF16)
28	        self.first = k.nc.dram_tensor("first", [CORES, ROWS, READ], BF16)
29	        self.near_part = Ring(a, "near_part", [P, READ], BF16, B + 33_792, 2, "attn1-attn2")
30	        self.far_part = Ring(a, "far_part", [P, WIDTH], BF16, B + 25_600, 2, "proj1-attn2")
31	        self.junk = Ring(a, "junk", [P, WIDTH], BF16, A + 24_576, 1, "load-attn1")
32	        self.xg = Ring(a, "xg", [P, WIDTH], BF16, A + 28_672, 2, "load-attn1")
33	        self.gain = a.sbuf("gain", [P, WIDTH], BF16, B + 25_600, "load-attn1")
34	        self.gain_row = a.sbuf("gain_row", [1, WIDTH], BF16, B + 29_696, "load")
35	        s = k.area(WORK, WORK_END)
36	        self.angles = [
37	            [s.take(name, [P, len(part), HEAD // 2], BF16, "load-attn1") for name in ("cos", "sin")] for part in ANGLE_PARTS
38	        ]
39	        self.root = s.take("root", [P, TILES], F32, "load-attn1")
40	        self.mean_square = s.take("mean_square", [P, TILES], F32, "load-attn1")
41	        self.raw = s.ring("raw", [P, TURNED, HEAD], BF16, 1, "attn1")
42	        self.qk = s.ring("qk", [P, TURNED, HEAD], BF16, 1, "attn1")
43	        self.part = s.ring("part", [P, 2, TURNED, HEAD], BF16, 1, "attn1")
44	        self.qkT = s.take("qkT", [P, TILES, TURNED, P], BF16, "attn1")
45	        self.v = s.take("v", [P, TILES, HEAD], BF16, "attn1")
46	        self.weights = s.ring("weights", [P, TILES, P], BF16, 2, "attn1")
47	        self.weightsT = s.ring("weightsT", [P, TILES, QUERIES, P], BF16, 1, "attn1")
48	        self.small = s.ring("small", [P, 4, QUERIES], F32, 4, "attn1")
49	        self.mix = k.area(X_OWN, Y_ALL).ring("mix", [P, QUERIES, P], BF16, TILES, "attn1-attn2")
50	        self.scaled, self.flipped, self.projected, self.heads, self.scored, self.weighted, self.mixed = {}, {}, {}, {}, {}, {}, {}
51	    def angles_of(self, i):
52	        part = next(n for n, tiles in enumerate(ANGLE_PARTS) if i in tiles)
53	        return [t[:, i - ANGLE_PARTS[part][0], :] for t in self.angles[part]]
~~~

The first grep pointed to src/longf/plan.py:9 for tiles of longf that share the arena with internlm. Which tiles written by near(1) to near(3) lie there, on which bytes and lives?

~~~text
$ cat -n src/longf/plan.py | sed -n '1,75p'
1	from src.common.arena import D
2	from src.common.memory import BIASES, EARLY, GATHERED, LATE, WEIGHTS2, WORK, WORK_END, X_OWN, Y_ALL
3	from src.common.types import BF16, CORES, F32, P
4	from src.longf.config import HALF, HEADS, HIDDEN_STEPS, NEAR, NEAR_OWN, NEAR_TILES, OWN, QKV, ROWS, STEPS, TILES, TOKENS, WIDTH
5	class Plan:
6	    def __init__(self, k):
7	        a = k.arena
8	        s = k.area(WEIGHTS2, X_OWN)
9	        self.w_qkv = s.take("w2_qkv", [P, STEPS, QKV], BF16, "load-attn2")
10	        self.w_o = s.take("w2_o", [P, STEPS, WIDTH], BF16, "load-ffn2")
11	        self.w_up = s.take("w2_up", [P, STEPS, HIDDEN_STEPS * P], BF16, "load-ffn2")
12	        self.w_down = s.take("w2_down", [P, HIDDEN_STEPS, WIDTH], BF16, "load-ffn2")
13	        s = k.area(BIASES, WORK)
14	        self.rows = s.take("rows", [ROWS, WIDTH], BF16, "load-ffn2")
15	        self.b_up = s.take("b_up", [HIDDEN_STEPS, P], BF16, "load-ffn2")
16	        self._attention(k)
17	        self._near(k)
18	        self._own(k)
19	    def _attention(self, k):
20	        s = k.area(EARLY, LATE)
21	        self.weights = s.ring("weights2", [P, 3, P], BF16, 4, "attn2-crit2")
22	        self.weightsT = s.ring("weights2T", [P, 3, P], BF16, 4, "attn2-crit2")
23	        self.small = s.ring("small2", [P, 4, HEADS], F32, 4, "attn2-crit2")
24	        self.qkv = s.take("qkv2", [P, TILES, QKV], BF16, "attn2-crit2")
25	        self.qkT = s.take("qk2T", [P, 2, TOKENS], BF16, "attn2-crit2")
26	        s = k.area(WORK, WORK_END - 1760)
27	        self.mix = s.take("mix2", [P, TOKENS], BF16, "attn2-ffn2")
28	        self.mix_all = s.take("mix2_all", [P, CORES, OWN], BF16, "attn2-ffn2")
29	        self.near_wide = s.take("near_wide", [NEAR, WIDTH], BF16, "crit2")
30	        self.scored, self.weighted, self.flipped = {}, {}, {}
31	    def _near(self, k):
32	        a = k.arena
33	        s = k.area(LATE, LATE + 24_576)
34	        self.xT = s.ring("x2T", [P, STEPS, P], BF16, 2, "attn2-crit2")
35	        self.near_mix = s.take("near_mix", [P, NEAR], BF16, "attn2-crit2")
36	        self.near_mask = s.take("near_mask", [NEAR, NEAR_TILES * P], BF16, "attn2-crit2")
37	        self.picks = [s.take("pick", [P, NEAR], BF16, "attn2-crit2") for _ in range(2)]
38	        self.near_hidden = s.take("near_hidden", [P, HIDDEN_STEPS, NEAR], BF16, "crit2")
39	        self.near_midT = s.take("near_midT", [P, STEPS, NEAR], BF16, "crit2")
40	        self.near_part = s.take("near_part", [NEAR, WIDTH], BF16, "crit2")
41	        self.near_rows = s.take("near_rows", [NEAR_OWN, WIDTH], BF16, "crit2")
42	        self.near_owners = s.take("near_owners", [NEAR, NEAR_OWN], BF16, "attn2-crit2")
43	        s = k.area(D + 3520, D + 8192)
44	        self.near_mix_all = s.take("near_mix_all", [P, CORES, NEAR], BF16, "load-crit2")
45	        self.near_parts = s.take("near_parts", [NEAR, WIDTH], BF16, "load-crit2")
46	        self.near_out_rows = a.sbuf("near_out_rows", [NEAR, WIDTH], BF16, D, "load-crit2")
47	        s = k.area(D + 1536, D + 3520)
48	        self.norms = s.take("norms", [P, 2, HALF], BF16, "attn2-ffn2")
49	        self.params = s.take("params", [P, 2 * STEPS + 1, 8], F32, "attn2-ffn2")
50	        s = k.area(WORK_END - 1760, WORK_END)
51	        self.scratch = s.ring("scratch2", [P, 24], F32, 2, "crit2-ffn2")
52	    def _own(self, k):
53	        s = k.area(X_OWN, Y_ALL)
54	        self.total = s.take("total2", [P, STEPS, OWN], BF16, "ffn2")
55	        self.midT = s.take("mid2T", [P, STEPS, OWN], BF16, "ffn2")
56	        s = k.area(WEIGHTS2, WEIGHTS2 + 4608)
57	        self.hidden = s.take("hidden2", [P, HIDDEN_STEPS, TOKENS], BF16, "ffn2-out")
58	        self.wide = s.take("wide2", [P, HALF], BF16, "ffn2-out")
59	        self.y = s.take("y2", [P, HALF], BF16, "ffn2-out")
60	        s = k.area(WEIGHTS2 + 4608, WEIGHTS2 + 13_824)
61	        self.part = [s.take("part2", [P, CORES, STEPS // 2, OWN], BF16, "moe") for _ in range(2)]
62	        s = k.area(GATHERED + 12_288, GATHERED + 20_480)
63	        self.midT_all = s.take("mid2T_all", [P, CORES, STEPS, OWN], BF16, "ffn2")
64	        self.x_own = s.take("x2_own", [P, HALF], BF16, "ffn2")
65	        self.eighth = s.take("b_down_eighth", [P, STEPS], F32, "ffn2")
66	        s = k.area(D + 28_672, D + 36_864)
67	        self.parts = [s.take("parts2", [P, CORES, STEPS // 2 * OWN], BF16, "ffn2") for _ in range(2)]
~~~

The longf plan showed near_wide, and scratch2 at the end of WORK, as tiles that near(2) writes; the internlm attention tiles share WORK, and by the printed layouts near_wide likely ends before qkT. The loads and marks read gave no wait cycle. Does separating bank 7 and moving weigh(0) after near(3) let the build pass?

The message says mix2_252 needs bytes on which qkv_245 is still live. The heads ring starts at bank 6 (program.py:19); five kv takes precede q(0,0), which gets bank 7. Three project2 takes of sums (longf/qkv.py:7) put near_attend(3), attention.py:51, in bank 7 too. The change's score.py:84-86 places near_attend(3) between q(0,0) and q(0,1) with turn_query. I-1199 waits for the bank, while q(0,1) stands behind it on the tensor queue, so qkv_245 is never freed. A second cycle likely stands behind it: weigh(0), score.py:86, takes pairs banks 2 and 3 between near(0) and near(1), while near_out holds them until near(2) reads it (near.py:26-37). Starting heads at bank 7 gives q(0,0) bank 6, and weigh(0) moves after near(3).

~~~diff
--- a/src/common/program.py
+++ b/src/common/program.py
@@ -16,7 +16,7 @@
         self.wide = Banks(self.arena, [2, 3, 4, 5], width=2)
         self.turns = Banks(self.arena, [5, 4])
         self.mixes = Banks(self.arena, [5])
-        self.heads = Banks(self.arena, [6, 7])
+        self.heads = Banks(self.arena, [7, 6])
         self.parts = Banks(self.arena, [4, 5])
         self.far = Banks(self.arena, [6, 7])
         self.near = Banks(self.arena, [2, 3])
--- a/src/score.py
+++ b/src/score.py
@@ -83,8 +83,8 @@
 LONGF = (
     near_attend(0), near(0), near_attend(1), flip_weights(4), q(0, 0), near_attend(2), mix(4), near_attend(3), mark_sent(2),
     load_lift(0, 1, after=2), load_lower(0),
-    near_part(4), q(0, 1), turn_query(), flip_rows(), flip_query(), far_part(1), weigh(0),
-    near(1), near(2), far_part(2), near_sum(4), near(3), near(4), near(5), near(6),
+    near_part(4), q(0, 1), turn_query(), flip_rows(), flip_query(), far_part(1),
+    near(1), near(2), far_part(2), near_sum(4), near(3), weigh(0), near(4), near(5), near(6),
     flip_weights(0), mix(0), far_part(3), flip2(3), project2(3), load_small(),
     near(7), mark_sent(3), load_lift(2, after=3), flip_heads2(3), far_part(4), far_part(0), weigh2(0), weigh2(1), load_own(), widen_gain(),
 )
~~~

The build likely gets past the mix2 slot and the near_out slot, since q(0,0) holds bank 6 while near_attend(3) takes bank 7, and weigh(0) comes after near_out is read. The check likely passes; a further slot wait in the WORK bytes is the main remaining risk.

~~~text
tile_stack_internlm_longf_tinymoe.py: 40 modules, 1521 lines
Relative error of output 0 in the simulator: 3.788e-03
Relative error of output 1 in the simulator: 7.064e-03
Relative error of output 2 in the simulator: 8.037e-03
1 passed
~~~

The fix was run again with one part left out at a time (lines of the changed kernel):
- src/common/program.py:19: needed; without it: E   concourse.bass_interp.DeadlockException: Deadlock detected!
- src/score.py:86: needed; without it: E   concourse.bass_interp.DeadlockException: Deadlock detected!

## Why

The changed src/score.py put near_attend(3) after q(0, 0) but before q(0, 1) and turn_query. By the ring counts, qkv_245 and mix2_252 both fell in PSUM bank 7. The build's deadlock message names that pair: I-1199 waited for mix2_252's slot while qkv_245 was live, with q(0, 1) still to come. A second overlap lay in banks 2 and 3: weigh(0) took pairs tiles after near(0) and before near(2) read near_out. With both cured the check passed; with either part left out it deadlocked. Those leave-out lines print no tile, so near_out as the second holder rests on the source. For these two pairs, the check failed where a bank was taken between an older tile's uses, and passed where banks differed or those uses did not straddle the taking.

Read before the verdict: src/schedule.py:20-98, src/schedule.py:99-178, src/internlm/qkv.py:1-75, src/common/program.py:1-60, src/common/arena.py:1-75, src/internlm/attention.py:1-60, src/longf/attention.py:1-75, src/longf/near.py:1-70.
